# Will this change to a Trainium2 kernel pass its check?

The kernel runs 3 model parts in a row (eva02, sana, gemma270) on the 8 cores of one Trainium2 chip. It is written with Tile and Bass and kept as a source tree under src/, which a build step joins into one file. The check builds it, runs it in the instruction-level simulator with the race detector on, and compares the outputs with a reference. The source before the change passes.

## The change

~~~diff
--- a/src/eva02/attend.py
+++ b/src/eva02/attend.py
@@ -88,11 +88,12 @@
         scores(m, L, s + 1)
         if tile == 1:
             rope.combine(m, L, "q", 1, peaks.next_bank(L), m.act)
-        if tile + 2 < TILES:
-            peaks.half(m, L, tile + 2, 1)
         values(m, L, s)
         if tile + 1 < TILES:
             peaks.move(m, L, tile + 1, SUMS, False, m.act if tile < 6 else m.dve)
+        if tile + 2 < TILES:
+            peaks.half(m, L, tile + 2, 1)
+        if tile + 1 < TILES:
             scores(m, L, s + 2)
         if tile == 6:
             turn_mix(m, L, cols, (0, 1, 2, 3, 4, 5), 4, m.dve)
--- a/src/eva02/norm_in.py
+++ b/src/eva02/norm_in.py
@@ -3,7 +3,7 @@
 from src.eva02 import config as C
 OP = mybir.AluOpType
 ACT = mybir.ActivationFunctionType
-PIECES = 4
+PIECES = 2
 EACH = C.KT // PIECES
 def moments(m, L):
     v, dve = m.nc.vector, m.dve
@@ -21,16 +21,19 @@
 def send(m, L, strided):
     m.pe.wait(L.z_at, m.const["eye_at"])
     done = []
-    for c in range(PIECES):
-        m.bank_wait(c)
-        out = m.psum.half_words(c, EACH * 128)
-        for j in range(EACH):
-            inst = m.nc.tensor.transpose(out[:, j * 128 : (j + 1) * 128], L.z0[:, EACH * c + j : C.D : 8], m.const["eye"])
+    for bank in range(4):
+        m.bank_wait(bank)
+        out = m.psum.half_words(bank, 256)
+        for j in range(2):
+            inst = m.nc.tensor.transpose(out[:, j * 128 : (j + 1) * 128], L.z0[:, 2 * bank + j : C.D : 8], m.const["eye"])
         done.append(m.pe.mark(inst))
-    L.h_at = []
-    for c, lane in zip(range(PIECES), (m.dve, m.act, m.dve, m.act)):
+    L.h_at, marks = [], []
+    for bank, lane in zip(range(4), (m.dve, m.act, m.dve, m.act)):
         lane.wait(strided.strided_at)
-        pieces = [(j * 128, L.mine[:, c, j * 128 : (j + 1) * 128], strided.gain(EACH * c + j), strided.shift(EACH * c + j)) for j in range(EACH)]
-        marks = turn.out_scaled(m, lane, c, pieces, done[c])
-        L.h_at.append(m.exchange.spread(f"h{c}", L.hT[:, c, :, :], L.mine[:, c, :], [marks[-1]], repeat="R p c -> S p R c"))
+        c, first = divmod(2 * bank, EACH)
+        pieces = [(j * 128, L.mine[:, c, (first + j) * 128 : (first + j + 1) * 128], strided.gain(2 * bank + j), strided.shift(2 * bank + j)) for j in range(2)]
+        marks += turn.out_scaled(m, lane, bank, pieces, done[bank])
+        if first + 2 == EACH:
+            L.h_at.append(m.exchange.spread(f"h{c}", L.hT[:, c, :, :], L.mine[:, c, :], marks, repeat="R p c -> S p R c"))
+            marks = []
 
--- a/src/eva02/plan.py
+++ b/src/eva02/plan.py
@@ -4,13 +4,13 @@
 class Plan:
     def __init__(self, m):
         s, place = m.sbuf, m.sbuf.place
-        self.hT = place("e_hT", [128, 4, C.CORES, 256], BF16, "early", 17408)
+        self.hT = place("e_hT", [128, 2, C.CORES, 512], BF16, "early", 17408)
         w = Shelf(s, "e", "work")
         self.cosT = w.put("cosT", [128, C.TOKENS], BF16)
         self.sinT = w.put("sinT", [128, C.TOKENS], BF16)
         self.raw = {"q": w.put("qb", [128, C.TOKENS], BF16), "k": w.put("kb", [128, C.TOKENS], BF16)}
         self.t = w.put("t", [128, 3, 2, 512], BF16)
-        self.mine = w.put("mine", [128, 4, 256], BF16)
+        self.mine = w.put("mine", [128, 2, 512], BF16)
         self.arm = {"q": w.put("qa", [128, C.TOKENS], BF16), "k": w.put("ka", [128, C.TOKENS], BF16)}
         self.peaks = w.put("peaks", [128, C.TOKENS], BF16)
         self.spread = w.put("spread", [128, 8, 128], BF16)
--- a/src/eva02/project.py
+++ b/src/eva02/project.py
@@ -5,6 +5,7 @@
 OP = mybir.AluOpType
 def trade(m, L):
     L.recv_at = m.exchange.spread("mix", L.recv, L.mixT, L.mixT_at, rearrange="R p (S t) -> S p R t")
+    m.stream.hold("e_down0", L.recv_at)
     warm.keep(m, 6, 6, *L.mixT_at)
 def project(m, L, rows):
     marks = []
--- a/src/schedule.py
+++ b/src/schedule.py
@@ -60,7 +60,6 @@
         m.preload("Silu")
         m.stream.issue(upto="e_up2")
         load_cache(m, G, "k", [])
-        m.stream.issue(upto=m.stream.loads[14].name)
         project.trade(m, E)
         scols.turn(3)
         gcols.turn(4)
~~~

## Review

The diff changes the shape of hT and mine, the number of h pieces, the peaks order in attend.py and the point where the stream is held. Which lines in src read or write hT, mine, h_at, PIECES, EACH, hold, issue, out_scaled and spread?

~~~text
$ grep -rnE '\bhT\b|\.mine\b|h_at\b|PIECES|\bEACH\b|\.hold\(|def hold|stream\.issue|def issue|out_scaled|norm_in|def spread|exchange\.spread|e_down0|recv_at' src
src/sana/mix.py:6:    return m.exchange.spread("shares", L.shares, L.part, [L.part_at], rearrange="R p (S c) -> S p R c")
src/sana/mix.py:11:    L.state_at = m.exchange.spread("state", L.state, L.total, [m.dve.mark(inst)], repeat="R p c -> S p (R c)")
src/sana/mix.py:12:    m.stream.hold("s_up2", L.state_at)
src/sana/norm_in.py:14:        m, L.m1, L.y0, L.z, L.hT, pieces, lambda k: cols.col("sana_g_a", k), lambda k: cols.col("sana_b_a", k), [(0, 8)]
src/sana/layer.py:2:from src.sana import config as C, ffn, mix, norm_in, project, qkv
src/sana/layer.py:7:    norm_in.turned(m, L, cols)
src/sana/project.py:27:    L.h2T_at = turn.normalized(m, L.m2, L.x1, L.z, L.hT, pieces, lambda k: cols.col("sana_g_m", k), lambda k: cols.col("sana_b_m", k))
src/sana/project.py:28:    L.peer_at = m.exchange.to_peer("s_hT", L.hT_peer, L.hT, [L.h2T_at[5], L.h2T_at[8]])
src/sana/plan.py:11:        self.hT = w.put("hT", [128, C.KT, 128], BF16)
src/sana/ffn.py:10:    for g, tokens in enumerate((L.hT, L.hT_peer)):
src/sana/qkv.py:10:    done = dense.group(m, BANKS[n] + c, C.CHUNK, lambda k: L.hT[:, k, :], lambda k: w[:, k, :], range(C.KT), bias, lambda k: L.hT_at[k])
src/sana/qkv.py:41:        done = dense.turned(m, c, lambda k, t: w[:, k, t * 128 : (t + 1) * 128], lambda k: L.hT[:, k, :], range(3), range(C.KT))
src/schedule.py:11:from src.sana import layer as sana, norm_in
src/schedule.py:55:        m.sp.wait(hello, E.h_at[-1])
src/schedule.py:61:        m.stream.issue(upto="e_up2")
src/schedule.py:63:        m.stream.issue(upto=m.stream.loads[14].name)
src/schedule.py:69:        eva02.rest(m, E, cols, rows, lambda half, mark: norm_in.moments(m, S, half, mark), beside_norm)
src/schedule.py:70:        load_cache(m, G, "v", [E.recv_at, *E.early_free])
src/schedule.py:71:        m.stream.issue(upto="s_up0")
src/schedule.py:82:        m.stream.issue()
src/common/turn.py:12:def out_scaled(m, lane, bank, pieces, after):
src/common/turn.py:38:        got = out_scaled(m, lane, bank, [(i * 128, out[:, k, :], scale(k), bias(k)) for i, k in places], turned)
src/common/stream.py:45:    def hold(self, name, *marks):
src/common/stream.py:47:    def issue(self, upto=None):
src/common/exchange.py:28:    def spread(self, name, out, in_, after, **pattern):
src/gemma270/project.py:27:    L.all_at = m.exchange.spread(
src/gemma270/ffn.py:49:    L.parts_at = m.exchange.spread("parts", L.parts, flat, [done], repeat="R p c -> S p R c")
src/gemma270/qkv.py:13:    L.h_at = m.dve.mark(v.tensor_tensor(L.h, ps[:, :, order.LAST], tables.one_plus(L, 0, 2), OP.mult))
src/gemma270/qkv.py:20:    m.pe.wait(L.h_at)
src/eva02/tokens.py:8:    m.stream.issue(upto="e_qkv")
src/eva02/norm_in.py:6:PIECES = 4
src/eva02/norm_in.py:7:EACH = C.KT // PIECES
src/eva02/norm_in.py:24:    for c in range(PIECES):
src/eva02/norm_in.py:26:        out = m.psum.half_words(c, EACH * 128)
src/eva02/norm_in.py:27:        for j in range(EACH):
src/eva02/norm_in.py:28:            inst = m.nc.tensor.transpose(out[:, j * 128 : (j + 1) * 128], L.z0[:, EACH * c + j : C.D : 8], m.const["eye"])
src/eva02/norm_in.py:30:    L.h_at = []
src/eva02/norm_in.py:31:    for c, lane in zip(range(PIECES), (m.dve, m.act, m.dve, m.act)):
src/eva02/norm_in.py:33:        pieces = [(j * 128, L.mine[:, c, j * 128 : (j + 1) * 128], strided.gain(EACH * c + j), strided.shift(EACH * c + j)) for j in range(EACH)]
src/eva02/norm_in.py:34:        marks = turn.out_scaled(m, lane, c, pieces, done[c])
(64 lines in all)
~~~

The list named turn.out_scaled in src/common/turn.py line 12, stream.hold in src/common/stream.py line 45 and spread in src/common/exchange.py line 28, but it was cut at 40 of 64 lines. Hazards so far: an h piece sent before all its writers finish, and a stream hold that arrives late or on a load already issued. How many marks does out_scaled return, and what does each cover?

~~~text
$ cat -n src/common/turn.py | sed -n '1,50p'
1	from concourse import mybir
2	OP = mybir.AluOpType
3	ACT = mybir.ActivationFunctionType
4	def blocks(m, bank, sources, after=()):
5	    m.pe.wait(m.const["eye_at"], *after)
6	    m.bank_wait(bank)
7	    out = m.psum.half_words(bank)
8	    for i, src in enumerate(sources):
9	        n = src.shape[1]
10	        inst = m.nc.tensor.transpose(out[0:n, i * 128 : i * 128 + src.shape[0]], src, m.const["eye"][0 : src.shape[0], 0 : src.shape[0]])
11	    return m.pe.mark(inst)
12	def out_scaled(m, lane, bank, pieces, after):
13	    lane.wait(after)
14	    marks = []
15	    for at, dst, scale, bias, *rows in pieces:
16	        src = m.psum.half_words(bank)[rows[0] if rows else slice(0, 128), at : at + dst.shape[1]]
17	        if lane is m.act:
18	            inst = m.nc.scalar.activation(dst, src, ACT.Identity, bias=bias, scale=scale)
19	        else:
20	            inst = m.nc.vector.tensor_scalar(dst, src, scale, bias, OP.mult, OP.add)
21	        marks.append(lane.mark(inst))
22	    m.bank_free(marks[-1], bank)
23	    return marks
24	def out_plain(m, lane, dst, src, bank, after):
25	    lane.wait(after)
26	    inst = m.nc.scalar.copy(dst, src) if lane is m.act else m.nc.vector.tensor_copy(dst, src)
27	    mark = lane.mark(inst)
28	    m.bank_free(mark, bank)
29	    return mark
30	def normalized(m, moments, x, z, out, pieces, scale, bias, again=()):
31	    marks, done = {}, []
32	    for ks, _, _ in pieces:
33	        cols = slice(ks[0] * 128, ks[-1] * 128 + 128)
34	        done.append(moments.rows(z[:, cols], x[:, cols]))
35	    for (ks, bank, lane), ready in zip(pieces, done):
36	        turned = blocks(m, bank, [z[:, k * 128 : (k + 1) * 128] for k in ks], [ready])
37	        places = [(i, k) for i, k in enumerate(ks)] + [(ks.index(b), k) for b, k in again if b in ks]
38	        got = out_scaled(m, lane, bank, [(i * 128, out[:, k, :], scale(k), bias(k)) for i, k in places], turned)
39	        marks |= {k: mark for (_, k), mark in zip(places, got)}
40	    return [marks[k] for k in sorted(marks)]
~~~

The first list placed hold and issue in src/common/stream.py at lines 45 and 47, and the diff adds a hold on e_down0 while dropping an issue call. What does hold do when the load is already issued, and what does issue wait for?

~~~text
$ cat -n src/common/stream.py | sed -n '1,80p'
1	from src.common import arena
2	from src.common.arena import BF16
3	def ktiles(w, a, b, rows=None):
4	    lo, hi = rows or (0, w.shape[0])
5	    return w[lo:hi, a:b].rearrange("(k p) n -> p k n", p=128)
6	class Load:
7	    def __init__(self, name, parts):
8	        self.name, self.parts = name, parts
9	        self.ready = self.freed = self.slot = None
10	        self.after = ()
11	class Stream:
12	    def __init__(self, m):
13	        self.m = m
14	        ring = m.sbuf.place("ring", [128, arena.SLOTS, arena.SLOT_BYTES // 2], BF16, "ring", 0)
15	        self.slots = [ring[:, i, :] for i in range(arena.SLOTS)]
16	        self.sems = [m.tc.alloc_semaphore(f"slot{i}") for i in range(arena.SLOTS)]
17	        self.level = [0] * arena.SLOTS
18	        self.loads, self.issued, self.by_name = [], 0, {}
19	    def plan(self, loads):
20	        for load in loads:
21	            i = len(self.loads)
22	            load.slot = i % arena.SLOTS
23	            self.level[load.slot] += 16 * len(load.parts)
24	            load.ready = (self.sems[load.slot], self.level[load.slot], None)
25	            self.loads.append(load)
26	            self.by_name[load.name] = load
27	    def view(self, load, part):
28	        at, shape, _ = load.parts[part]
29	        n = 1
30	        for d in shape[1:]:
31	            n *= d
32	        flat = self.slots[load.slot][0 : shape[0], at : at + n]
33	        return flat if len(shape) == 2 else flat.rearrange("p (a b) -> p a b", b=shape[2])
34	    def use(self, name, part=0):
35	        load = self.by_name[name]
36	        self.m.pe.wait(load.ready)
37	        return self.view(load, part)
38	    def use_all(self, name, n):
39	        load = self.by_name[name]
40	        self.m.pe.wait(load.ready)
41	        tiles = sum(shape[1] for _, shape, _ in load.parts)
42	        return self.slots[load.slot][:, 0 : tiles * n].rearrange("p (k n) -> p k n", n=n)
43	    def done(self, name, mark):
44	        self.by_name[name].freed = mark
45	    def hold(self, name, *marks):
46	        self.by_name[name].after = marks
47	    def issue(self, upto=None):
48	        lane = self.m.sp
49	        while self.issued < len(self.loads):
50	            i = self.issued
51	            load = self.loads[i]
52	            if i >= arena.SLOTS:
53	                lane.wait(self.loads[i - arena.SLOTS].freed)
54	            lane.wait(*load.after)
55	            for part, (_, _, source) in enumerate(load.parts):
56	                lane.e.dma_start(out=self.view(load, part), in_=source).then_inc(self.sems[load.slot], 16)
57	            self.issued += 1
58	            if load.name == upto:
59	                return
~~~

The first list placed spread at src/common/exchange.py line 28, and the diff calls it twice for h rather than four times. Which semaphores, counts and queues does each spread take, and does the number of calls or the size change them?

~~~text
$ cat -n src/common/exchange.py | sed -n '1,80p'
1	from concourse.replica_groups import get_cc_xor_peer_info, get_hbm_peer
2	from src.common.arena import FP32, WIDTH
3	ARMS, CORES = 128, 8
4	ENGINES = 8
5	def route_to_first(logical):
6	    peer = get_cc_xor_peer_info(logical, logical % CORES)
7	    mask, kept = peer.peer_dma_mask, 0
8	    for bit in range(16):
9	        if mask >> bit & 1 and kept.bit_count() < ENGINES:
10	            kept |= 1 << bit
11	    assert kept.bit_count() == ENGINES
12	    return peer.peer_pid, peer.peer_routing_id, kept
13	class Exchange:
14	    PAIR_ENGINES = 16
15	    def __init__(self, m):
16	        self.m = m
17	        self.at = 0
18	        self.sent = {}
19	    def box(self, name, shape, dtype):
20	        n = WIDTH[dtype]
21	        for d in shape[1:]:
22	            n *= d
23	        t = self.m.sbuf.place(name, shape, dtype, "mail", self.at)
24	        self.at += -(-n // 32) * 32
25	        return t
26	    def semaphores(self, name):
27	        return self.m.tc.alloc_semaphore(f"{name}_there"), self.m.tc.alloc_semaphore(f"{name}_here")
28	    def spread(self, name, out, in_, after, **pattern):
29	        m = self.m
30	        there, here = self.semaphores(name)
31	        m.pool.wait(*after)
32	        m.nc.gpsimd.remote_dma_broadcast_einops(out, in_, remote_sem=there, local_sem=here, **pattern)
33	        self.sent[name] = (here, m.nc.gpsimd.remote_dma_broadcast_local_sem_inc, None)
34	        return (there, 16, None)
35	    def hello(self, after):
36	        out = self.box("hello", [128, 8, 2], FP32)
37	        return self.spread("hello", out, self.m.const["zero"][:, 0:2], [after], repeat="R p c -> S p R c")
38	    def to_peer(self, name, out, in_, after):
39	        m, g = self.m, self.m.nc.gpsimd
40	        there, here = self.semaphores(name)
41	        m.pool.wait(*after)
42	        for arm in g.switch_core_id(n=ARMS):
43	            peer = get_hbm_peer(arm.pa)
44	            assert peer.peer_dma_mask.bit_count() == self.PAIR_ENGINES
45	            g.remote_dma(out, in_, there, here, peer.peer_pid, peer.peer_routing_id, peer.peer_dma_mask)
46	        self.sent[name] = (here, self.PAIR_ENGINES, None)
47	        return (there, self.PAIR_ENGINES, None)
48	    def to_first(self, name, whole, in_, after):
49	        m, g = self.m, self.m.nc.gpsimd
50	        there, here = self.semaphores(name)
51	        m.pool.wait(*after)
52	        for arm in g.switch_core_id(n=ARMS):
53	            rank = arm.logical % CORES
54	            if rank:
55	                g.remote_dma(whole[rank * 128 : (rank + 1) * 128, :], in_, there, here, *route_to_first(arm.logical))
56	            else:
57	                g.sem_inc(here, ENGINES)
58	        self.sent[name] = (here, ENGINES, None)
59	        m.named.append(whole)
60	        return there
61	    def await_at_first(self, there, whole):
62	        m, s = self.m, self.m.nc.sync
63	        total = (CORES - 1) * ENGINES
64	        s.wait_ge(there, (m.pid == 0) * total)
65	        s.clobber_nop([s.lower_ap(whole)])
66	        m.also[m.sp.mark(s.nop())] = [whole]
67	    def pass_after(self, mark, whole):
68	        m, s = self.m, self.m.nc.sync
69	        m.sp.wait(mark)
70	        s.keepalive_nop([s.lower_ap(whole)])
71	        m.also[m.sp.mark(s.nop())] = [whole]
72	    def settle(self, *arrivals):
73	        self.m.pool.wait(*self.sent.values(), *arrivals)
~~~

out_scaled returns one mark per piece, spread has one semaphore pair per name, and hold takes effect only if set before the load is issued. The first list was cut before most of src/eva02. In that folder, who reads hT, mine and h_at, where are recv and its neighbours placed, and which code names h pieces or holds loads?

~~~text
$ grep -rnE 'hT\b|\.mine\b|h_at\b|\.hold\(|e_down0|recv|sent\[|early|peaks\.|stream\.done' src/eva02
src/eva02/norm_in.py:30:    L.h_at = []
src/eva02/norm_in.py:33:        pieces = [(j * 128, L.mine[:, c, j * 128 : (j + 1) * 128], strided.gain(EACH * c + j), strided.shift(EACH * c + j)) for j in range(EACH)]
src/eva02/norm_in.py:35:        L.h_at.append(m.exchange.spread(f"h{c}", L.hT[:, c, :, :], L.mine[:, c, :], [marks[-1]], repeat="R p c -> S p R c"))
src/eva02/layer.py:11:        m.dve.mark(m.nc.vector.memset(L.zhT[0 : C.OLD, g, C.HID_KT - 1, :], 0.0))
src/eva02/layer.py:41:    L.zh_at, L.zhT_at = {}, {}
src/eva02/layer.py:50:    m.stream.hold("s_o0", part_at)
src/eva02/project.py:7:    L.recv_at = m.exchange.spread("mix", L.recv, L.mixT, L.mixT_at, rearrange="R p (S t) -> S p R t")
src/eva02/project.py:15:        marks.append(dense.group(m, half, 512, lambda k: L.recv[:, k, :], lambda k: views[k // 3][:, k % 3, cols], range(8), bias, lambda k: L.recv_at))
src/eva02/project.py:17:        m.stream.done(f"e_o{i}", marks[1])
src/eva02/plan.py:7:        self.hT = place("e_hT", [128, 4, C.CORES, 256], BF16, "early", 17408)
src/eva02/plan.py:13:        self.mine = w.put("mine", [128, 4, 256], BF16)
src/eva02/plan.py:32:        self.recv = m.exchange.box("e_recv", [128, 8, 128], BF16)
src/eva02/plan.py:41:        self.zhT = f.put("zhT", [128, 2, C.HID_KT, 128], BF16)
src/eva02/ffn.py:19:                m.stream.done(f"e_{name}{c}", marks[name])
src/eva02/ffn.py:43:        marks.append(dense.group(m, base + half, 512, lambda k: L.zhT[:, g, k, :], rhs, range(C.HID_KT), bias, lambda k: L.zhT_at[g][k]))
src/eva02/ffn.py:46:        m.stream.done(f"e_down{i}", marks[1])
src/eva02/attend.py:17:            q, k = (L.arm[n][peaks.rows(h), :] for n in "qk")
src/eva02/attend.py:21:        row = L.peaks[peaks.rows(h), at].unsqueeze(1).to_broadcast([64, 4, 128])
src/eva02/attend.py:22:        inst = m.nc.tensor.matmul(m.psum.bank(pair + h), L.minus[peaks.rows(h), :], row, start=False, stop=True, skip_group_check=True)
src/eva02/attend.py:65:    peaks.whole(m, L, 0, (0, 2))
src/eva02/attend.py:66:    peaks.half(m, L, 1, 0, (4, 5))
src/eva02/attend.py:69:    peaks.half(m, L, 1, 1, (0, 1))
src/eva02/attend.py:70:    peaks.move(m, L, 0, 4, True, m.act)
src/eva02/attend.py:74:    peaks.join(m, L, 1)
src/eva02/attend.py:75:    peaks.half(m, L, 2, 0, (5, 4))
src/eva02/attend.py:78:    L.early_free = [L.v_done]
src/eva02/attend.py:79:    m.stream.done("e_qkv", L.v_done)
src/eva02/attend.py:85:                peaks.join(m, L, tile + 1)
src/eva02/attend.py:87:                peaks.half(m, L, tile + 2, 0)
src/eva02/attend.py:90:            rope.combine(m, L, "q", 1, peaks.next_bank(L), m.act)
src/eva02/attend.py:92:            peaks.half(m, L, tile + 2, 1)
src/eva02/attend.py:95:            peaks.move(m, L, tile + 1, SUMS, False, m.act if tile < 6 else m.dve)
src/eva02/hidden.py:21:    L.zh_at[g] = []
src/eva02/hidden.py:25:        L.zh_at[g].append(m.dve.mark(inst))
src/eva02/hidden.py:30:        done = turn.blocks(m, bank, [L.zh[:, g, a:b] for a, b in spans[ks[0] : ks[-1] + 1]], [L.zh_at[g][(spans[ks[-1]][1] - 1) // C.CHUNK]])
src/eva02/hidden.py:34:            pieces.append((j * 128, L.zhT[rows, g, k, :], cols.col("eva02_g_hid", k)[rows, :], cols.col("eva02_b_hid", k)[rows, :], rows))
src/eva02/qkv.py:11:        m.pe.wait(L.h_at[c])
src/eva02/qkv.py:16:                tokens = L.hT[:, c, 4 * g : 4 * g + 4, j * 128 : (j + 1) * 128]
src/eva02/qkv.py:33:        inst = m.nc.tensor.matmul(out, L.hT[:, c, tile, j * 128 : (j + 1) * 128], L.w["v"][:, k, :], start=k == 0, stop=k == 7)
~~~

The stream's ring is placed with names and sizes from arena, as src/common/stream.py line 14 shows, and hT is placed in an area named early at 17408. Where do early, ring, mail and work lie, how many slots has the ring, and what does half_words hand out?

~~~text
$ cat -n src/common/arena.py | sed -n '1,80p'
1	from concourse import mybir
2	FP32, BF16 = mybir.dt.float32, mybir.dt.bfloat16
3	WIDTH = {FP32: 4, BF16: 2}
4	BASE, END = 16512, 228320
5	SLOT_BYTES, SLOTS = 7168, 15
6	REGIONS = {
7	    "const": 10624,
8	    "ring": SLOT_BYTES * SLOTS,
9	    "early": 34816,
10	    "mail": 15680,
11	}
12	REGIONS["work"] = END - BASE - sum(REGIONS.values())
13	def region_start(name):
14	    at = BASE
15	    for key, size in REGIONS.items():
16	        if key == name:
17	            return at
18	        at += size
19	    raise KeyError(name)
20	class Sbuf:
21	    def __init__(self, nc):
22	        self.nc = nc
23	        self.placed = {}
24	        nc.alloc_sbuf_tensor("slab", [128, END - BASE], mybir.dt.uint8)
25	        assert nc.sbuf_base == END, nc.sbuf_base
26	    def place(self, name, shape, dtype, region, offset):
27	        n = WIDTH[dtype]
28	        for d in shape[1:]:
29	            n *= d
30	        assert offset % 32 == 0 and offset + n <= REGIONS[region], f"{name}: {offset}+{n} > {REGIONS[region]}"
31	        at = region_start(region) + offset
32	        self.placed[name] = self.nc.alloc_sbuf_tensor_at(name, list(shape), dtype, offset=at)[:]
33	        return self.placed[name]
34	    def touched(self, instructions):
35	        aps = [getattr(a, "bass_ap", None) for i in instructions for a in (*i.ins, *i.outs)]
36	        names = {a.tensor.name for a in aps if a is not None}
37	        return [t for t in self.placed.values() if t.tensor.name in names]
38	class Shelf:
39	    def __init__(self, sbuf, prefix, region, offset=0):
40	        self.sbuf, self.prefix, self.region, self.at = sbuf, prefix, region, offset
41	    def put(self, name, shape, dtype):
42	        n = WIDTH[dtype]
43	        for d in shape[1:]:
44	            n *= d
45	        t = self.sbuf.place(f"{self.prefix}_{name}", shape, dtype, self.region, self.at)
46	        self.at += -(-n // 32) * 32
47	        return t
48	class Psum:
49	    def __init__(self, nc):
50	        self.t = nc.alloc_psum_tensor("banks", [128, 8, 512], FP32)
51	        self.free = [None] * 8
52	    def bank(self, b, cols=512):
53	        return self.t[:, b, 0:cols]
54	    def banks(self, b, n):
55	        return self.t[:, b : b + n, :]
56	    def half_words(self, b, cols=1024):
57	        return self.t[:, b, :].bitcast(BF16)[:, 0:cols]
~~~

The diff removes an issue call from src/schedule.py near line 63, and the first list shows further issue calls at lines 61, 71 and 82. What does the cache load at line 62 wait for and follow on its queue?

~~~text
$ cat -n src/schedule.py | sed -n '18,97p'
18	    if a == 0:
19	        nc.sync.dma_start(out=order.blocks(out[:, :])[0], in_=own)
20	    target = out[:, :].rearrange("(p s) d -> p s d", s=8)
21	    source = sent.rearrange("(s p) d -> p s d", s=8)
22	    nc.sync.dma_start(out=target[a:b, 1:8], in_=source[a:b, 1:8], cond=pid == 0)
23	def program(tc, ins, outs):
24	    nc = tc.nc
25	    y0_all = nc.dram_tensor("y0_all", [1024, 1024], outs[0].dtype)[:, :]
26	    y1_all = nc.dram_tensor("y1_all", [1024, 1152], outs[0].dtype)[:, :]
27	    m = Machine(tc, ins)
28	    m.stream, m.exchange = Stream(m), Exchange(m)
29	    m.pid = nc.sync.partition_id()
30	    m.stream.plan(eva_loads(ins) + sana_loads(ins) + gemma_loads(ins))
31	    E = EvaPlan(m)
32	    S = SanaPlan(m, E.y)
33	    G = GemmaPlan(m, S.y)
34	    shelf = Shelf(m.sbuf, "c", "const")
35	    consts.place(m, shelf)
36	    cols = consts.Columns(m, shelf, "e", EVA_COLS)
37	    scols = consts.Columns(m, shelf, "s", SANA_COLS)
38	    gcols = consts.Columns(m, shelf, "g", gemma_cols())
39	    rows = consts.Rows(m, shelf, 2496)
40	    strided = consts.Strided(m, shelf, "eva02_g_a", "eva02_b_a")
41	    with m.section("eva02"):
42	        consts.load(m, m.act)
43	        tokens.load_own(m, E)
44	        consts.build(m)
45	        hello = m.exchange.hello(m.const["ones_at"])
46	        for x in (cols, scols, gcols, rows):
47	            x.clear()
48	        strided.load(m.act)
49	        tokens.load_trig(m, E)
50	        cols.load(m.act)
51	        eva02.begin(m, E)
52	        eva02.fill(m, E)
53	        strided.widen()
54	        eva02.projections(m, E, cols, strided)
55	        m.sp.wait(hello, E.h_at[-1])
56	        rows.load(m.sp, ROWS)
57	        scols.load(m.sp)
58	        gcols.load(m.sp)
59	        attend.run(m, E, cols)
60	        m.preload("Silu")
61	        m.stream.issue(upto="e_up2")
62	        load_cache(m, G, "k", [])
63	        m.stream.issue(upto=m.stream.loads[14].name)
64	        project.trade(m, E)
65	        scols.turn(3)
66	        gcols.turn(4)
67	        turn_keys = lambda groups, banks, lane=m.act: [cache.turn_keys(m, G, n, bank, lane) for n, bank in zip(groups, banks)]
68	        beside_norm = lambda i: turn_keys(*(((0, 1, 2), (4, 5, 6)), ((3, 4, 5), (2, 3, 7)))[i])
69	        eva02.rest(m, E, cols, rows, lambda half, mark: norm_in.moments(m, S, half, mark), beside_norm)
70	        load_cache(m, G, "v", [E.recv_at, *E.early_free])
71	        m.stream.issue(upto="s_up0")
72	    with m.section("sana"):
73	        m.preload("Gelu_apprx_tanh")
74	        there = []
75	        def beside_norm():
76	            there.append(m.exchange.to_first("y0", y0_all, E.y, E.y_at))
77	            turn_keys((6, 7), (6, 0))
78	        def beside_state():
79	            turn_keys((8, 9), (4, 5), m.dve)
80	            gemma_tables.build(m, G, gcols)
81	        sana.to_norm(m, S, scols, rows, beside_norm, beside_state)
82	        m.stream.issue()
83	    with tc.manual_schedule(engines={mybir.EngineType.SP}):
84	        last_sections(m, E, S, G, scols, rows, outs, there, y0_all, y1_all)
85	def last_sections(m, E, S, G, scols, rows, outs, there, y0_all, y1_all):
86	    nc, wait = m.nc, m.exchange
87	    with m.section("y0_there"):
88	        wait.await_at_first(there[0], y0_all)
89	    store(nc, m.pid, outs[0], y0_all, E.y)
90	    with m.section("sana_ffn"):
91	        sana.from_norm(m, S, scols, rows)
92	    with m.section("gemma270_scores"):
93	        m.preload("Exp")
94	        there.append(wait.to_first("y1", y1_all, S.y, S.y_at))
95	        gemma.to_scores(m, G, S.y_at)
96	    with m.section("y1_there"):
97	        wait.await_at_first(there[1], y1_all)
~~~

The lists gave readers of hT in src/eva02/qkv.py at lines 11 to 33, and early_free is [L.v_done]. Arena gives early 34816 bytes; hT keeps 2 x 8 x 512 x 2 = 16384 bytes, as before with 4 x 8 x 256 x 2. Do these readers derive c and j from the new piece size?

~~~text
$ cat -n src/eva02/qkv.py | sed -n '1,60p'
1	from concourse import mybir
2	from src.eva02 import norm_in
3	from src.eva02.norm_in import EACH
4	ACT = mybir.ActivationFunctionType
5	BANKS = {("k", 0): 4, ("k", 1): 5, ("q", 0): 6, ("q", 1): 6}
6	def project(m, L, parts, cols):
7	    for n, g in parts:
8	        m.bank_wait(BANKS[n, g])
9	    marks = {}
10	    for c in range(norm_in.PIECES):
11	        m.pe.wait(L.h_at[c])
12	        for n, g in parts:
13	            m.pe.wait(L.w_at[n])
14	            for j in range(EACH):
15	                k = EACH * c + j
16	                tokens = L.hT[:, c, 4 * g : 4 * g + 4, j * 128 : (j + 1) * 128]
17	                marks[n, g] = m.nc.tensor.matmul(m.psum.bank(BANKS[n, g]), L.w[n][:, k, :], tokens, start=k == 0, stop=k == 7)
18	            if c == norm_in.PIECES - 1:
19	                marks[n, g] = m.pe.mark(marks[n, g])
20	    for n, g in parts:
21	        m.act.wait(marks[n, g], cols.ready)
22	        dst, bank = L.raw[n][:, g * 512 : (g + 1) * 512], BANKS[n, g]
23	        L.raw_at[n, g] = m.act.mark(m.nc.scalar.activation(dst, m.psum.bank(bank), ACT.Identity, bias=cols.col(f"eva02_b_{n}", 0), scale=1.0))
24	        m.bank_free(L.raw_at[n, g], bank)
25	def project_v(m, L, tile):
26	    bank = 7 - tile // 4
27	    if tile % 4 == 0:
28	        m.bank_wait(bank)
29	    m.pe.wait(L.w_at["v"])
30	    out = m.psum.bank(bank)[:, (tile % 4) * 128 : (tile % 4 + 1) * 128]
31	    for k in range(8):
32	        c, j = divmod(k, EACH)
33	        inst = m.nc.tensor.matmul(out, L.hT[:, c, tile, j * 128 : (j + 1) * 128], L.w["v"][:, k, :], start=k == 0, stop=k == 7)
34	    L.v_done = m.pe.mark(inst)
35	    if tile % 4 == 3:
36	        keep_v(m, L, tile // 4, bank)
37	def keep_v(m, L, g, bank):
38	    m.act.wait(L.v_done, L.va_ones)
39	    src = m.psum.bank(bank).rearrange("p (t h e) -> p t h e", t=4, h=2)
40	    for h in range(2):
41	        L.va_at = m.act.mark(m.nc.scalar.copy(L.va[:, g * 4 : g * 4 + 4, h, 0:64], src[:, :, h, :]))
42	    m.bank_free(L.va_at, bank)
~~~

The schedule drops the issue up to index 14 before trade, the arena gives 15 slots, and attend.py moves peaks.half past values and move. In src/eva02/attend.py, what bank, tile buffer and engine order do scores and values use?

~~~text
$ cat -n src/eva02/attend.py | sed -n '1,80p'
1	from concourse import mybir
2	from src.eva02 import peaks, qkv, rope
3	OP = mybir.AluOpType
4	ACT = mybir.ActivationFunctionType
5	SUMS = 7
6	TILES = 8
7	def scores(m, L, step):
8	    tile, part = divmod(step, 2)
9	    pair = 2 * ((step + 1) % 2)
10	    at = slice(tile * 128, (tile + 1) * 128)
11	    for h in range(2):
12	        m.bank_wait(pair + h)
13	    for j in range(4):
14	        key = (4 * part + j) * 128
15	        for h in range(2):
16	            out = m.psum.bank(pair + h)[:, j * 128 : (j + 1) * 128]
17	            q, k = (L.arm[n][peaks.rows(h), :] for n in "qk")
18	            m.nc.tensor.matmul(out, k[:, key : key + 128], q[:, at], start=j == 0, stop=False, skip_group_check=True)
19	    m.pe.wait(L.row_at[tile])
20	    for h in range(2):
21	        row = L.peaks[peaks.rows(h), at].unsqueeze(1).to_broadcast([64, 4, 128])
22	        inst = m.nc.tensor.matmul(m.psum.bank(pair + h), L.minus[peaks.rows(h), :], row, start=False, stop=True, skip_group_check=True)
23	    m.act.wait(m.pe.mark(inst), L.p_free[step % 3])
24	    src = m.psum.banks(pair, 2).rearrange("p a b -> p (a b)")
25	    mark = m.act.mark(m.nc.scalar.activation(L.p[:, step % 3, :], src, ACT.Exp, bias=m.const["zero"][:, 0:1], scale=0.125))
26	    m.bank_free(mark, pair, pair + 1)
27	    L.p_at[step % 3] = mark
28	def values(m, L, step):
29	    tile, part = divmod(step, 2)
30	    m.pe.wait(L.p_at[step % 3], L.va_at, L.row_at.get(tile + 1) if part else None)
31	    if part == 0:
32	        m.bank_wait(SUMS)
33	    for j in range(4):
34	        for h in range(2):
35	            out = m.psum.bank(SUMS)[:, h * 65 : h * 65 + 65]
36	            at = h * 512 + j * 128
37	            inst = m.nc.tensor.matmul(
38	                out, L.p[:, step % 3, at : at + 128], L.va[:, 4 * part + j, h, 0:65], start=part + j + h == 0, stop=part == 1 and j == 3, skip_group_check=True
39	            )
40	    L.p_free[step % 3] = m.pe.mark(inst)
41	def divide(m, L, tile):
42	    v, dve = m.nc.vector, m.dve
43	    dve.wait(L.p_free[(2 * tile + 1) % 3])
44	    src = m.psum.bank(SUMS, 130).rearrange("p (h e) -> p h e", e=65)
45	    over = L.over[:, tile, :]
46	    dve.wait(dve.mark(v.reciprocal(over, src[:, :, 64])))
47	    out = L.mix[:, tile, :].rearrange("p (h e) -> p h e", h=2)
48	    L.mix_at[tile] = dve.mark(v.tensor_tensor(out, src[:, :, 0:64], over.unsqueeze(2).to_broadcast([128, 2, 64]), OP.mult))
49	    m.bank_free(L.mix_at[tile], SUMS)
50	def turn_mix(m, L, cols, tiles, bank, lane):
51	    m.pe.wait(*(L.mix_at[tile] for tile in tiles))
52	    m.bank_wait(bank)
53	    ps = m.psum.half_words(bank, 128 * len(tiles))
54	    for i, tile in enumerate(tiles):
55	        inst = m.nc.tensor.transpose(ps[:, i * 128 : (i + 1) * 128], L.mix[:, tile, :], m.const["eye"])
56	    lane.wait(m.pe.mark(inst))
57	    dst, bias = L.mixT[:, tiles[0] * 128 : tiles[-1] * 128 + 128], cols.col("eva02_b_v", 0)
58	    if lane is m.act:
59	        inst = m.nc.scalar.activation(dst, ps, ACT.Identity, bias=bias, scale=1.0)
60	    else:
61	        inst = m.nc.vector.tensor_scalar(dst, ps, bias, None, OP.add)
62	    L.mixT_at.append(lane.mark(inst))
63	    m.bank_free(L.mixT_at[-1], bank)
64	def run(m, L, cols):
65	    peaks.whole(m, L, 0, (0, 2))
66	    peaks.half(m, L, 1, 0, (4, 5))
67	    qkv.project(m, L, [("q", 1)], cols)
68	    rope.products(m, L, "q", 1, m.pool, 0)
69	    peaks.half(m, L, 1, 1, (0, 1))
70	    peaks.move(m, L, 0, 4, True, m.act)
71	    scores(m, L, 0)
72	    for tile in (4, 5):
73	        qkv.project_v(m, L, tile)
74	    peaks.join(m, L, 1)
75	    peaks.half(m, L, 2, 0, (5, 4))
76	    for tile in (6, 7):
77	        qkv.project_v(m, L, tile)
78	    L.early_free = [L.v_done]
79	    m.stream.done("e_qkv", L.v_done)
80	    L.mixT_at = []
~~~

The schedule showed the removed issue call, with the next one after rest; the place of e_down0 among the loads is still open, as is the body of peaks used by attend.py. Which lines define the Load lists, bank_wait, bank_free and SP waits?

~~~text
$ grep -rnE 'Load\(|_loads|def (whole|half|move|join|next_bank|rows)\b|def bank_(wait|free)|\.sp\.wait|nc\.sync|m\.sp\b|next_bank' src
src/sana/plan.py:39:            out.append(Load(f"s_{n}{c}", [(0, [128, C.KT, C.CHUNK], ktiles(w[n], c * C.CHUNK, (c + 1) * C.CHUNK))]))
src/sana/plan.py:41:        out.append(Load(f"s_up{c}", [(0, [128, C.KT, b - a], ktiles(w["mup"], a, b))]))
src/sana/plan.py:43:        out.append(Load(f"s_down{i}", [(0, [128, 3, C.D], ktiles(w["mdown"][i * 384 : (i + 1) * 384, :], 0, C.D))]))
src/sana/plan.py:45:    out.append(Load("s_down3", tail))
src/schedule.py:8:from src.eva02.plan import Plan as EvaPlan, loads as eva_loads
src/schedule.py:10:from src.gemma270.plan import Plan as GemmaPlan, cols as gemma_cols, load_cache, loads as gemma_loads
src/schedule.py:12:from src.sana.plan import Plan as SanaPlan, loads as sana_loads
src/schedule.py:19:        nc.sync.dma_start(out=order.blocks(out[:, :])[0], in_=own)
src/schedule.py:22:    nc.sync.dma_start(out=target[a:b, 1:8], in_=source[a:b, 1:8], cond=pid == 0)
src/schedule.py:29:    m.pid = nc.sync.partition_id()
src/schedule.py:30:    m.stream.plan(eva_loads(ins) + sana_loads(ins) + gemma_loads(ins))
src/schedule.py:55:        m.sp.wait(hello, E.h_at[-1])
src/schedule.py:56:        rows.load(m.sp, ROWS)
src/schedule.py:57:        scols.load(m.sp)
src/schedule.py:58:        gcols.load(m.sp)
src/schedule.py:108:    nc.sync.dma_start(out=outs[2][:, :], in_=G.rows[0:16, :])
src/common/norm.py:24:    def rows(self, out, in_):
src/common/stream.py:48:        lane = self.m.sp
src/common/machine.py:47:        self.sp = Lane(tc, nc.sync, "sp")
src/common/machine.py:73:    def bank_wait(self, bank):
src/common/machine.py:75:    def bank_free(self, mark, *banks):
src/common/exchange.py:62:        m, s = self.m, self.m.nc.sync
src/common/exchange.py:66:        m.also[m.sp.mark(s.nop())] = [whole]
src/common/exchange.py:68:        m, s = self.m, self.m.nc.sync
src/common/exchange.py:69:        m.sp.wait(mark)
src/common/exchange.py:71:        m.also[m.sp.mark(s.nop())] = [whole]
src/gemma270/plan.py:54:        Load("g_q0", [(0, [128, 5, 640], ktiles(w["q"], 0, 640))]),
src/gemma270/plan.py:55:        Load("g_q1k", [(0, [128, 5, 384], ktiles(w["q"], 640, 1024)), (1920, [128, 5, 256], ktiles(w["k"], 0, 256))]),
src/gemma270/plan.py:56:        Load("g_vg", [(0, [128, 5, 256], ktiles(w["v"], 0, 256)), (1280, [128, 5, 256], ktiles(w["gate"], 0, 256))]),
src/gemma270/plan.py:57:        Load("g_o0", [(0, [128, 5, 640], ktiles(w["o"], 0, 640, (0, 640)))]),
src/gemma270/plan.py:58:        Load("g_o1d", [(0, [128, 3, 640], ktiles(w["o"], 0, 640, (640, 1024))), (1920, [128, 2, 640], ktiles(w["down"], 0, 640))]),
src/gemma270/plan.py:59:        Load("g_up", [(0, [128, 5, 256], ktiles(w["up"], 0, 256))]),
src/gemma270/plan.py:62:    m.sp.wait(*after)
src/gemma270/plan.py:68:            batch.add(m.sp, dst[:, b, :, :, :].rearrange("p t f e -> p t (f e)"), src.rearrange("(t p) e -> p t e", p=128))
src/eva02/tokens.py:6:    b.add(m.sp, L.own, order.blocks(m.ins["eva02_x"][:, :])[bass.ds(m.pid, 1)].squeeze(0))
src/eva02/tokens.py:13:        b.add(m.sp, L.w[n], m.ins[f"eva02_w_{n}"].rearrange("(p k) n -> p k n", k=8))
src/eva02/plan.py:53:    out = [Load("e_qkv", [])]
src/eva02/plan.py:55:        out.append(Load(f"e_o{i}", [(0, [128, b - a, C.D], ktiles(w["o"][a * 128 : b * 128, :], 0, C.D))]))
src/eva02/plan.py:58:            out.append(Load(f"e_{n}{c}", [(0, [128, C.KT, C.CHUNK], ktiles(w[n], c * C.CHUNK, (c + 1) * C.CHUNK))]))
src/eva02/plan.py:60:        out.append(Load(f"e_down{i}", [(0, [128, 3, C.D], ktiles(w["down"][i * 384 : (i + 1) * 384, :], 0, C.D))]))
(50 lines in all)
~~~

qkv.py takes EACH and PIECES from norm_in, so its c and j follow the new layout. attend.py lines 85 to 95 place half between join and move, and the bodies are in src/eva02/peaks.py. Which bank does half take, which buffer does it write, and does move or next_bank read state that half sets?

~~~text
$ cat -n src/eva02/peaks.py | sed -n '1,80p'
1	from concourse import mybir
2	OP = mybir.AluOpType
3	X = mybir.AxisListType.X
4	BANKS = (4, 5, 6)
5	def rows(h):
6	    return slice(64 * h, 64 * h + 64)
7	def next_bank(L):
8	    L.bank_turn = getattr(L, "bank_turn", -1) + 1
9	    return BANKS[L.bank_turn % len(BANKS)]
10	def score(m, L, tile, half, banks):
11	    m.pe.wait(L.arm_at["q", tile // 4], L.arm_at["k", half])
12	    for bank in banks:
13	        m.bank_wait(bank)
14	    for h, bank in enumerate(banks):
15	        q, k = (L.arm[n][rows(h), :] for n in "qk")
16	        inst = m.nc.tensor.matmul(m.psum.bank(bank), q[:, tile * 128 : (tile + 1) * 128], k[:, half * 512 : half * 512 + 512], start=True, stop=True)
17	    L.scored[tile, half] = m.pe.mark(inst)
18	def whole(m, L, tile, pairs):
19	    for half in range(2):
20	        score(m, L, tile, half, [pair + half for pair in pairs])
21	    m.dve.wait(L.filled)
22	    for h, pair in enumerate(pairs):
23	        m.dve.wait(L.scored[tile, 1])
24	        src = m.psum.banks(pair, 2).rearrange("p a b -> p (a b)")
25	        L.rounded[tile] = m.dve.mark(m.nc.vector.tensor_reduce(L.spread[:, tile, 64 * h : 64 * h + 1], src, X, OP.max))
26	        m.bank_free(L.rounded[tile], pair, pair + 1)
27	def half(m, L, tile, half, banks=None):
28	    banks = banks or [next_bank(L), next_bank(L)]
29	    score(m, L, tile, half, banks)
30	    for h, bank in enumerate(banks):
31	        m.dve.wait(L.scored[tile, half])
32	        L.peak_at[tile, half] = m.dve.mark(m.nc.vector.tensor_reduce(L.peak[:, tile, h, half : half + 1], m.psum.bank(bank), X, OP.max))
33	        m.bank_free(L.peak_at[tile, half], bank)
34	def join(m, L, tile):
35	    m.dve.wait(L.peak_at[tile, 1], L.filled)
36	    first, second = L.peak[:, tile, :, 0], L.peak[:, tile, :, 1]
37	    L.rounded[tile] = m.dve.mark(m.nc.vector.tensor_tensor(L.spread[:, tile, 0:128:64], first, second, OP.max))
38	def move(m, L, tile, bank, fresh, lane):
39	    m.pe.wait(L.rounded[tile], L.filled)
40	    if fresh:
41	        m.bank_wait(bank)
42	    out = m.psum.bank(bank)[:, 384:512]
43	    lane.wait(m.pe.mark(m.nc.tensor.matmul(out, L.spread[:, tile, :], m.const["eye"], start=fresh, stop=True, skip_group_check=True)))
44	    copy = m.nc.scalar.copy if lane is m.act else m.nc.vector.tensor_copy
45	    L.row_at[tile] = lane.mark(copy(L.peaks[:, tile * 128 : (tile + 1) * 128], out))
46	    if fresh:
47	        m.bank_free(L.row_at[tile], bank)
~~~

peaks.py shows that half takes two next_bank banks of 4, 5, 6 and touches neither spread nor SUMS, while move reads spread, is called here with SUMS and does not call next_bank, so the moved call keeps its bank order. Open: the loads after e_up2 up to index 14 now follow rest in the program. Which stream.issue calls exist in src, and how are Lane waits emitted?

~~~text
$ grep -rnE 'stream\.issue|^(HID|CHUNK|TOKENS|OLD|D|KT)[A-Z_]* =|^[A-Z_, ]*HID|wait_ge|_wait_sem|wait_op|def (wait|section|keep|loads)|add_dep|for i, \(a|for n in \("(gate|up)|for c in range\(C|for i in range|critical|manual_sched' src
src/sana/config.py:1:D, HID, HEADS, HEAD = 1152, 2880 // 2, 36, 32
src/sana/config.py:3:KT = D // 128
src/sana/config.py:4:CHUNK = 384
src/sana/config.py:5:CHUNKS = D // CHUNK
src/sana/config.py:6:SPANS = tuple((c * CHUNK, (c + 1) * CHUNK) for c in range(CHUNKS))
src/sana/config.py:8:HID_KT = -(-HID // 128)
src/sana/config.py:9:OLD = 128 * HID_KT - HID
src/sana/project.py:8:    for c in range(C.CHUNKS):
src/sana/plan.py:34:def loads(ins):
src/sana/plan.py:38:        for c in range(C.CHUNKS):
src/sana/plan.py:42:    for i in range(3):
src/sana/ffn.py:22:            for i in range(len(tiles)):
src/sana/ffn.py:30:    views = [m.stream.use_all(f"s_down{i}", C.D) for i in range(4)]
src/sana/ffn.py:37:    for i in range(4 if g == 0 else 0):
src/sana/qkv.py:14:    for c in range(C.CHUNKS):
src/sana/qkv.py:21:    for c in range(C.CHUNKS):
src/sana/qkv.py:39:    for c in range(C.CHUNKS):
src/schedule.py:61:        m.stream.issue(upto="e_up2")
src/schedule.py:63:        m.stream.issue(upto=m.stream.loads[14].name)
src/schedule.py:71:        m.stream.issue(upto="s_up0")
src/schedule.py:82:        m.stream.issue()
src/schedule.py:83:    with tc.manual_schedule(engines={mybir.EngineType.SP}):
src/common/warm.py:1:def keep(m, bank, count, *after):
src/common/stream.py:15:        self.slots = [ring[:, i, :] for i in range(arena.SLOTS)]
src/common/stream.py:16:        self.sems = [m.tc.alloc_semaphore(f"slot{i}") for i in range(arena.SLOTS)]
src/common/machine.py:19:    def wait(self, *marks):
src/common/machine.py:27:                    self.e.wait_ge(sem, value)
src/common/machine.py:55:    def section(self, name):
src/common/machine.py:61:        with self.tc.tile_critical(name=name, done=done):
src/common/consts.py:8:    for i in range(0, 128, 2):
src/common/consts.py:36:    for i in range(4):
src/common/exchange.py:64:        s.wait_ge(there, (m.pid == 0) * total)
src/common/pair.py:5:    for i, (a, b) in enumerate(spans):
src/common/pair.py:16:    for i, (a, b) in enumerate(spans):
src/gemma270/config.py:5:KT = D // 128
src/gemma270/config.py:8:TOKENS = SEQS * CORES
src/gemma270/plan.py:51:def loads(ins):
src/gemma270/qkv.py:19:    tiles = [(views[0], i) for i in range(5)] + [(views[1], i) for i in range(3)] + [(views[2], i) for i in range(2)] + [(views[3], i) for i in range(2)]
src/eva02/tokens.py:8:    m.stream.issue(upto="e_qkv")
src/eva02/config.py:1:D, HIDDEN, HEADS, HEAD = 1024, 2688, 16, 64
(58 lines in all)
~~~

The grep showed stream.issue at src/schedule.py lines 61, 63, 71 and 82 and in src/eva02/tokens.py line 8, and waits emitted as wait_ge in src/common/machine.py line 27; it was cut at 40 of 58 lines, so the lengths of the eva02 load list and the rest of the folder stay unread. Does the check confirm that the later loads and the two wider h pieces are ordered?

## Verdict

1. The change sends h in two pieces of 512 columns, moves the second peaks.half behind values and move, and issues the loads after e_up2 behind rest, with e_down0 held on recv_at.
2. Layout: hT stays 16384 bytes at early + 17408, 33792 of 34816; mine stays 2048 bytes. qkv.py lines 10-17 and 32-33 derive c and j from EACH, and k = 2 * bank + j picks the same gain, shift and column.
3. Partial piece: formerly marks[-1] on one lane covered a piece. Now DVE and ACT both write each piece; out_scaled returns its marks (turn.py 21-23), norm_in adds both lanes' lists, and spread makes the pool queue wait on them (exchange.py 31). Closed.
4. Peaks: half uses two banks of 4, 5, 6; move writes SUMS 384:512 and takes no next_bank. join reads peak_at one iteration later, and values waits at most for the row_at of tile + 1, which the moved half of tile + 2 does not feed. Closed.
5. Stream: hold precedes the later issue. SP waits for recv_at and v_done, both ahead of the FFN, before the e_down loads; PE waits on load.ready. No cycle appears in the lines read. The load order in eva02/plan.py and SP work inside rest were not read, so this stays open and weighs most; it likely costs only time.
6. Likely result: passes.

Forecast: passes.

## The check

~~~text
tile_stack_eva02_sana_gemma270.py: 43 modules, 1849 lines
Relative error of output 0 in the simulator: 4.699e-03
Relative error of output 1 in the simulator: 4.260e-03
Relative error of output 2 in the simulator: 5.579e-03
1 passed
~~~

## What the pass rests on

The check passed, with relative errors of 4.699e-03, 4.260e-03 and 5.579e-03, so the wider h pieces and later loads gave no failure; a pass alone does not name the guard. The wait chosen is the one on both lanes' marks before each h spread. Does the kernel fail when the spread waits only for the last mark?

Each h piece in L.mine is now written by two engines: DVE writes its first half and ACT its second. The list marks carries both lanes' marks into exchange.spread, whose pool.wait(*after) orders the remote broadcast behind both writers. With marks[-1:] the pool queue waits for the last ACT write alone, and ACT's own waits, on the PE transpose and strided_at, do not cover the DVE writes. The broadcast of L.mine should then be unordered with the DVE writes, and the race detector should likely report a data race.

~~~diff
--- a/src/eva02/norm_in.py
+++ b/src/eva02/norm_in.py
@@ -34,6 +34,6 @@
         pieces = [(j * 128, L.mine[:, c, (first + j) * 128 : (first + j + 1) * 128], strided.gain(2 * bank + j), strided.shift(2 * bank + j)) for j in range(2)]
         marks += turn.out_scaled(m, lane, bank, pieces, done[bank])
         if first + 2 == EACH:
-            L.h_at.append(m.exchange.spread(f"h{c}", L.hT[:, c, :, :], L.mine[:, c, :], marks, repeat="R p c -> S p R c"))
+            L.h_at.append(m.exchange.spread(f"h{c}", L.hT[:, c, :, :], L.mine[:, c, :], marks[-1:], repeat="R p c -> S p R c"))
             marks = []
 
~~~

Data race: the race detector likely stops the run with RaceCondition on e_mine, between a DVE tensor_scalar write from turn.py line 20 and the h0 broadcast's read from exchange.py line 32.

~~~text
tile_stack_eva02_sana_gemma270.py: 43 modules, 1849 lines
E   concourse.bass_interp.WorkerRaceCondition: Worker process crashed during simulation: 1 (exit code 1), 2 (exit code 1), 3 (exit code 1), 4 (exit code 1), 5 (exit code 1), 6 (exit code 1), 7 (exit code 1), 8 (exit code 1)
E   Worker 1 raised bass_rust.RaceCondition: Single-core race (core 0)
E   READ(timed_kernel/e_mine_103) without proper synchronization with prior op WRITE(timed_kernel/e_mine_103) which is DVE instruction #11, but this READ is only synchronized with DVE instructions through #10.
E   Prior Instruction I-294 : DVE TensorScalarPtr wait:S[pe_count]>=2 out=[dt.bfloat16@timed_kernel/e_mine_103_set:[[1024, 128], [1, 128]]] in=[dt.bfloat16@banks_set:[[8192, 128], [1, 128]], dt.float32@timed_kernel/c_strided_214_set:[[16, 128], [1, 1]], dt.float32@timed_kernel/c_strided_214_set+8:[[16, 128], [1, 1]]] op0=AluOpType.mult reverse0=False op1=AluOpType.add reverse1=False apply_transpose=False is_tensor_scalar_addr=False is_scalar_tensor_tensor=False is_tensor_tensor_scan=False negate_second_output=False  update:S[dve_count]++1 layer=timed_kernel
E   Current Instruction I-301 :  PL RemoteDMABroadcastHostgenTriggerAnt wait:S[act_count]>=5 out=[dt.bfloat16@timed_kernel/e_hT_97_set:[[8192, 128], [1, 4096]]] in=[dt.bfloat16@timed_kernel/e_mine_103_set:[[1024, 128], [1, 512]]] contiguous_bytes=1024 remote_sem=131 remote_sem_name=h0_there local_sem_update=SyncUpdate(sync_type='semaphore', id=132, ant_name='h0_here', update_mode='sem-add-imm', update_value=16, update_reg=None) src_stride_d=0 src_stride_i=262144 src_stride_j=0 dst_stride_s=1024 dst_stride_i=262144 dst_stride_j=0 dim_i=128 dim_j=1 dst_shared=False cce=0 cce_dtype=0 replica_group_size=8 port_peer_only=False  layer=timed_kernel
E   Prior WRITE AP: PhysicalAccessPattern(ap=[[1024, 128], [1, 128]], offset=0, dtype=dt.bfloat16, dynamic_ap_info=None, memref='timed_kernel/e_mine_103', memsetref='timed_kernel/e_mine_103_set', shape_register=None, bass_ap=None)
E   Current READ AP: PhysicalAccessPattern(ap=[[1024, 128], [1, 512]], offset=0, dtype=dt.bfloat16, dynamic_ap_info=None, memref='timed_kernel/e_mine_103', memsetref='timed_kernel/e_mine_103_set', shape_register=None, bass_ap=None)
E   Shadow view of prior WRITE:76
E   Shadow view of current READ:95
E   Prior Instruction Traceback:
E     File "test_sim_stack_eva02_sana_gemma270.py", line 1161, in test_tile_stack_eva02_sana_gemma270
E       _rtest()
E     File "test_sim_stack_eva02_sana_gemma270.py", line 867, in test_tile_stack_eva02_sana_gemma270
E       _ret = tile_stack_eva02_sana_gemma270_kernel(tc, ins, outs)
E     File "src/main.py:12, in tile_stack_eva02_sana_gemma270_kernel
E       schedule__program(tc, ins, outs)
E     File "src/schedule.py:54, in schedule__program
E       eva02_layer__projections(m, E, cols, strided)
E     File "src/eva02/layer.py:20, in eva02_layer__projections
E       eva02_norm_in__send(m, L, strided)
E     File "src/eva02/norm_in.py:35, in eva02_norm_in__send
E       marks += common_turn__out_scaled(m, lane, bank, pieces, done[bank])
E     File "src/common/turn.py:20, in common_turn__out_scaled
E       inst = m.nc.vector.tensor_scalar(dst, src, scale, bias, common_turn__OP.mult, common_turn__OP.add)
E   Current Instruction Traceback:
E     File "test_sim_stack_eva02_sana_gemma270.py", line 1161, in test_tile_stack_eva02_sana_gemma270
E       _rtest()
E     File "test_sim_stack_eva02_sana_gemma270.py", line 867, in test_tile_stack_eva02_sana_gemma270
E       _ret = tile_stack_eva02_sana_gemma270_kernel(tc, ins, outs)
E     File "src/main.py:12, in tile_stack_eva02_sana_gemma270_kernel
E       schedule__program(tc, ins, outs)
E     File "src/schedule.py:54, in schedule__program
E       eva02_layer__projections(m, E, cols, strided)
E     File "src/eva02/layer.py:20, in eva02_layer__projections
E       eva02_norm_in__send(m, L, strided)
E     File "src/eva02/norm_in.py:37, in eva02_norm_in__send
E       L.h_at.append(m.exchange.spread(f"h{c}", L.hT[:, c, :, :], L.mine[:, c, :], marks[-1:], repeat="R p c -> S p R c"))
E     File "src/common/exchange.py:32, in spread
E       m.nc.gpsimd.remote_dma_broadcast_einops(out, in_, remote_sem=there, local_sem=here, **pattern)
E     File "concourse/bass.py", line 830, in remote_dma_broadcast_einops
E   caused by RuntimeError: in instruction I-301: OpDebugInfo(OpDebugInfoData { op_name: None, tensorizer_id: None, filename: Some("tile_stack_eva02_sana_gemma270.py"), lineno: Some(93), bass_funcname: Some("common_exchange__Exchange.spread"), kernel_name: Some("test_tile_stack_eva02_sana_gemma270:timed_kernel"), 
E   (The other workers' errors are in this exception's `raised`, and on stderr.)
1 failed
~~~

## Why

In the changed src/eva02/norm_in.py, DVE writes the first 256 columns of each h piece of L.mine and ACT the last 256. The list marks gathers both engines' marks, and pool.wait(*after) in exchange.spread puts the broadcast behind them. With marks[-1:] the h0 broadcast carried only a wait for act_count>=5, and the run ended in RaceCondition on e_mine: the read was synchronized with DVE instructions through #10, while the write was #11. The runs do not isolate the moved peaks.half, the later issue of loads or the hold on e_down0; the kernel passed with all of them. In these versions the h broadcast held where its wait covered the last write of each engine that wrote the piece, and failed where one writing engine was left out.

Read before the verdict: src/common/turn.py:1-50, src/common/stream.py:1-80, src/common/exchange.py:1-80, src/common/arena.py:1-80, src/schedule.py:18-97, src/eva02/qkv.py:1-60, src/eva02/attend.py:1-80, src/eva02/peaks.py:1-80.
